# Will this change to a Trainium2 kernel pass its check?

The kernel runs 4 model parts in a row (aimv2, gmlpb, mamba370, rnnt) on the 8 cores of one Trainium2 chip. It is written with Tile and Bass and kept as a source tree under src/, which a build step joins into one file. The check builds it, runs it in the instruction-level simulator with the race detector on, and compares the outputs with a reference. The source before the change passes.

## The change

~~~diff
--- a/src/aimv2/config.py
+++ b/src/aimv2/config.py
@@ -1,6 +1,5 @@
-from src.common.dims import A, AB, ABC, B, C, D
-T, DIM, HID, HEADS = 1280, 1024, 2816, 8
-SCALE, EPS = 0.088388348, 1e-5
+from src.common.dims import A, AB, B, C, D
+T, DIM, SCALE = 1280, 1024, 0.088388348
 TILES = 10
 CHUNKS = [(0, 512, 3), (512, 512, 7), (1024, 256, 9)]
 BLOCKS = [(0, 512), (512, 512), (1024, 256)]
@@ -8,6 +7,5 @@
 GROUPS = [(0, 4), (4, 4), (8, 2)]
 CLASSES = [(0, 0, 480, "send1a", 0, 8, 0, A), (0, 480, 32, "send1a", 0, 8, A, B), (1, 0, 256, "send1a", 0, 8, AB, C),
            (1, 256, 256, "send1b", 0, 4, 0, D), (2, 0, 256, "send1b", 4, 4, 0, D)]
-GROUP_TOKENS = [(0, ABC), (ABC, D)]
 HID_GROUPS = [(0, 3), (3, 3), (6, 3), (9, 3), (12, 3), (15, 3), (18, 3), (21, 1)]
 
--- a/src/gmlpb/dense_out.py
+++ b/src/gmlpb/dense_out.py
@@ -1,4 +1,3 @@
-from src.aimv2.down import first_sums
 from src.common.dims import ABC, ALU
 from src.common.pe import warm
 from src.common.section import finished, section
@@ -28,5 +27,5 @@
         warm(k, k.bank[4], 8)
         finished(k, "send4", (dve, norm_in(k, c, k.bank[6])))
         tap_diagonals(k)
-        first_sums(k, 1, k.bank[7], 8)
+        warm(k, k.bank[4], 10)
 
--- a/src/mamba370/config.py
+++ b/src/mamba370/config.py
@@ -1,4 +1,4 @@
 T, DIM, INNER, HEADS, HEAD = 512, 1024, 2048, 4, 64
-Z, VAL, PUT, GET, DT = 0, 256, 512, 640, 768
+Z, VAL, DT = 0, 256, 768
 BEHIND = [(0, 384), (384, 256), (640, 128)]
 
--- a/src/mamba370/sequence.py
+++ b/src/mamba370/sequence.py
@@ -1,4 +1,4 @@
-from src.aimv2.down import first_out, rest_sums
+from src.aimv2.down import first_out, first_sums, rest_sums
 from src.common.pe import Feed, warm
 from src.common.section import behind, finished, section
 from src.mamba370 import link
@@ -16,12 +16,11 @@
         ready = step_sizes(k, k.bank[6])
         k.pe.hold(nc.sync)
         k.stream.issue("rback0")
+        rows = biases(k, k.io[0])
+        k.stream.issue("mwo10")
         nc.scalar.preload_act_table_set(EXP)
         p.tile(2, nc.vector, k.dve)
         ready = softplus(k, ready)
-        k.dve.hold(nc.sync, first_out(k, 1, k.bank[7]))
-        rows = biases(k, k.io[0])
-        k.stream.issue("mwo10")
         p.tile(3, nc.scalar, k.act)
         p.tile(0, nc.vector, k.dve)
         mix = Mix(k, [k.bank[5], k.bank[6]], running_sum(k, ready, k.bank[6], k.bank[0]))
@@ -36,14 +35,14 @@
         got, copied = link.links(k, [(k.dve, p.u[3]), (k.act, mix.rows), *p.evac.values()], [k.bank[1], k.bank[2], k.bank[0]])
         p.conv(1)
         finished(k, "pre", (k.pe, k.pe.n))
-        k.dve.hold(nc.tensor, mix.columns)
-        p.gate(0, k.bank[7])
         mix.spread(2)
+        first_sums(k, 1, k.bank[7], 8)
         mix.fade(1)
         mix.join(0)
         k.dve.hold(nc.tensor, got)
         k.act.hold(nc.tensor, copied)
         vd = link.values(k, p.u[1], k.bank[1])
+        gated = p.gate(0, k.bank[2])
         mix.acc = k.bank[3:5]
         mix.product(0, vd)
         mix.fade(2)
@@ -51,6 +50,7 @@
         mix.join(1)
         mix.product(1, vd)
         mix.fade(3)
+        k.dve.hold(nc.tensor, gated)
         p.gate(1, k.bank[2])
         k.stream.release("wf", k.pe, k.pe.n)
         k.stream.issue("mwo11")
@@ -64,6 +64,7 @@
         finished(k, ["rrow", "bo", "bmd"], (k.io[0], rows))
         finished(k, "send5_0", (k.pool, first))
         finished(k, "send5_1", (k.dve, end))
+        first_out(k, 1, k.bank[7])
         behind(k)
         Feed(rest_sums(k, k.bank[0], 0, 8)).drain()
 
--- a/src/rnnt/config.py
+++ b/src/rnnt/config.py
@@ -1,3 +1,2 @@
-DIM, GATES, MLP = 512, 1536, 2048
-EPS = 1e-5
+DIM, GATES = 512, 1536
 
--- a/src/rnnt/plan.py
+++ b/src/rnnt/plan.py
@@ -1,8 +1,9 @@
+from src.common.arena import EXTRA
 from src.common.arena import WORK as W
 from src.common.dims import A, BF16, F32, STEPS
 from src.rnnt.config import DIM, GATES
 PLAN = {
-    "rrow": (W, [1, GATES], BF16),
+    "rrow": (EXTRA + 1024, [1, GATES], BF16),
     "rxT": (W + 41760, [128, 4, A], BF16),
     "drive": (W + 42272, [128, 2, DIM], BF16),
     "trT": (W + 45344, [128, STEPS + 1, 128], BF16),
@@ -11,8 +12,8 @@
     "hb": (W + 49184, [128, 128], BF16),
     **{n: (W + 49440 + 512 * i, [128, 128], F32) for i, n in enumerate(("rg", "zg", "ng", "rn", "rn2", "zh", "omz", "nt"))},
     "trC": (W + 53536, [128, 4, 64], BF16),
-    "bo": (W + 3072, [128, 128], BF16),
-    "bmd": (W + 3328, [128, 128], BF16),
+    "bo": (EXTRA + 4096, [128, 128], BF16),
+    "bmd": (EXTRA + 4352, [128, 128], BF16),
     "x3": (W + 54048, [128, 2, 128], F32),
     "rhn": (W + 55072, [128, 2, 128], BF16),
     "rhT": (W + 55584, [128, 4, 64], BF16),
~~~

## Review

The change moves first_sums and first_out, moves rrow, bo and bmd to EXTRA, and reorders gate and biases. What does src/mamba370/sequence.py hold before the change, and in what order?

~~~text
$ cat -n src/mamba370/sequence.py | sed -n '1,80p'
1	from src.aimv2.down import first_out, rest_sums
2	from src.common.pe import Feed, warm
3	from src.common.section import behind, finished, section
4	from src.mamba370 import link
5	from src.mamba370.mix import Mix
6	from src.mamba370.project import Project, in_order
7	from src.mamba370.steps import running_sum, softplus, step_sizes
8	from src.rnnt.loads import biases
9	EXP = "exp_and_others"
10	def sequence(k):
11	    nc = k.nc
12	    with section(k, "mamba_sequence"):
13	        p = Project(k, k.bank[1:3], k.bank[3:5])
14	        for lane, c in in_order(k):
15	            lane.hold(nc.tensor, c)
16	        ready = step_sizes(k, k.bank[6])
17	        k.pe.hold(nc.sync)
18	        k.stream.issue("rback0")
19	        nc.scalar.preload_act_table_set(EXP)
20	        p.tile(2, nc.vector, k.dve)
21	        ready = softplus(k, ready)
22	        k.dve.hold(nc.sync, first_out(k, 1, k.bank[7]))
23	        rows = biases(k, k.io[0])
24	        k.stream.issue("mwo10")
25	        p.tile(3, nc.scalar, k.act)
26	        p.tile(0, nc.vector, k.dve)
27	        mix = Mix(k, [k.bank[5], k.bank[6]], running_sum(k, ready, k.bank[6], k.bank[0]))
28	        k.pool.hold(nc.tensor)
29	        p.conv(2)
30	        p.tile(1, nc.scalar, k.act)
31	        mix.spread(0)
32	        p.conv(3)
33	        mix.fade(0)
34	        mix.spread(1)
35	        p.conv(0)
36	        got, copied = link.links(k, [(k.dve, p.u[3]), (k.act, mix.rows), *p.evac.values()], [k.bank[1], k.bank[2], k.bank[0]])
37	        p.conv(1)
38	        finished(k, "pre", (k.pe, k.pe.n))
39	        k.dve.hold(nc.tensor, mix.columns)
40	        p.gate(0, k.bank[7])
41	        mix.spread(2)
42	        mix.fade(1)
43	        mix.join(0)
44	        k.dve.hold(nc.tensor, got)
45	        k.act.hold(nc.tensor, copied)
46	        vd = link.values(k, p.u[1], k.bank[1])
47	        mix.acc = k.bank[3:5]
48	        mix.product(0, vd)
49	        mix.fade(2)
50	        mix.spread(3)
51	        mix.join(1)
52	        mix.product(1, vd)
53	        mix.fade(3)
54	        p.gate(1, k.bank[2])
55	        k.stream.release("wf", k.pe, k.pe.n)
56	        k.stream.issue("mwo11")
57	        mix.join(2)
58	        first = mix.finish(0, nc.gpsimd, k.pool)
59	        mix.product(2, vd)
60	        warm(k, k.bank[0], 4)
61	        mix.join(3)
62	        mix.product(3, vd)
63	        end = mix.finish(1, nc.vector, k.dve)
64	        finished(k, ["rrow", "bo", "bmd"], (k.io[0], rows))
65	        finished(k, "send5_0", (k.pool, first))
66	        finished(k, "send5_1", (k.dve, end))
67	        behind(k)
68	        Feed(rest_sums(k, k.bank[0], 0, 8)).drain()
~~~

Lines 22 to 26 show that first_out with bank 7 stands before biases, and the hold on nc.sync uses its result; line 40 gives bank 7 to p.gate. What do first_sums, first_out and rest_sums read, write and wait for?

~~~text
$ cat -n src/aimv2/down.py | sed -n '1,80p'
1	from src.common.dims import ABC, ALU, D
2	from src.common.section import finished
3	TILES = 22
4	def first_sums(k, n, bank, lo=0, hi=TILES, last_use=False):
5	    nc = k.nc
6	    for f in range(lo, hi):
7	        k.stream.ready(nc.tensor, f"down{n}{f // 8}")
8	        last = nc.tensor.matmul(bank[0:ABC, :], k["hid"][:, f, 0:ABC], k[f"down{n}{f // 8}"][:, f % 8, :], start=f == 0, stop=f == TILES - 1)
9	    return k.pe(last)
10	def first_out(k, n, bank):
11	    k.pe.hold(k.nc.vector)
12	    cols = slice(512 * n, 512 * n + 512)
13	    c = k.dve(k.nc.vector.tensor_tensor(k["y0_0"][:, cols], bank[0:ABC, :], k["x1_0"][:, cols], ALU.add))
14	    finished(k, "y0_0", (k.dve, c))
15	    return c
16	def rest_sums(k, bank, lo, hi):
17	    nc = k.nc
18	    for f in range(lo, hi):
19	        for n in range(2):
20	            k.stream.ready(nc.tensor, f"down{n}{f // 8}")
21	            last = nc.tensor.matmul(bank[D * n:D * n + D, :], k["hid"][:, f, ABC:ABC + D], k[f"down{n}{f // 8}"][:, f % 8, :], start=f == 0, stop=f == TILES - 1)
22	        if f == hi - 1:
23	            k.pe(last)
24	        if f % 2:
25	            yield
26	def rest_out(k, bank):
27	    k.pe.hold(k.nc.vector)
28	    finished(k, "y0_1", (k.dve, k.dve(k.nc.vector.tensor_tensor(k["y0_1"][:], bank[:], k["x1_1"][:], ALU.add))))
~~~

Hazards so far: bytes of EXTRA shared with others, bank 7 accumulation left open longer, and lost waits before biases. Which tiles lie in EXTRA?

~~~text
$ grep -rnE 'EXTRA|\bRECV\b|TOTAL' src
src/aimv2/plan.py:2:from src.common.arena import CONST, EXTRA, RECV
src/aimv2/plan.py:23:    "send1a": (RECV + 14848, [128, 8, ABC], BF16),
src/aimv2/plan.py:24:    "send1b": (EXTRA + 6144, [128, 8, D], BF16),
src/aimv2/plan.py:28:    "recv1a": (RECV, [128, 8, ABC], BF16),
src/aimv2/plan.py:29:    "recv1b": (RECV + 1536, [128, 8, D], BF16),
src/common/arena.py:4:TOTAL = 206 * KB
src/common/arena.py:6:RECV = 6 * KB
src/common/arena.py:11:EXTRA = RING + SLOT * SLOTS
src/common/arena.py:15:        self.slab = nc.alloc_sbuf_tensor("arena", [128, TOTAL], mybir.dt.uint8)
src/gmlpb/plan.py:1:from src.common.arena import EXTRA, RECV
src/gmlpb/plan.py:5:WPP = [W + 12352, W + 13888, W + 16640, W + 18176, *(EXTRA + 1536 * i for i in range(4))]
src/gmlpb/plan.py:22:    "recv2": (RECV + 2560, [ABC, CORES, 192], BF16),
src/gmlpb/plan.py:23:    "recv3_0": (RECV + 5632, [ABC, CORES, ABC], BF16),
src/gmlpb/plan.py:24:    "recv3_1": (RECV + 7168, [ABC, CORES, ABC], BF16),
src/mamba370/plan.py:1:from src.common.arena import EXTRA, RECV
src/mamba370/plan.py:11:    "recv4": (RECV + 8704, [128, CORES, 4, AB], BF16),
src/mamba370/plan.py:16:    **{n: (EXTRA + 64 * i, [128, 4, 4], F32) for i, n in enumerate(("xb", "ab", "da", "runp"))},
src/mamba370/plan.py:17:    "parts": (EXTRA + 256, [128, 4, 12], BF16),
src/mamba370/plan.py:34:    "send5_0": (EXTRA + 6144, [128, CORES, AB], BF16),
src/mamba370/plan.py:35:    "send5_1": (EXTRA + 7168, [128, CORES, AB], BF16),
src/mamba370/plan.py:36:    "recv5_0": (RECV + 12800, [128, CORES, AB], BF16),
src/mamba370/plan.py:37:    "recv5_1": (RECV + 13824, [128, CORES, AB], BF16),
~~~

The tiles in EXTRA are send1b at 6144, four WPP slots at 0, 1536, 3072 and 4608, the mamba tiles at 0 to 256 and above, and send5_0 and send5_1 at 6144 and 7168. The new rrow, 1024 to 4096, meets the first three WPP slots. Which gmlpb tile takes WPP, and what is its size?

~~~text
$ cat -n src/gmlpb/plan.py | sed -n '1,60p'
1	from src.common.arena import EXTRA, RECV
2	from src.common.arena import WORK as W
3	from src.common.dims import ABC, BF16, CORES, F32
4	from src.gmlpb.config import DIM, HALF, T
5	WPP = [W + 12352, W + 13888, W + 16640, W + 18176, *(EXTRA + 1536 * i for i in range(4))]
6	PLAN = {
7	    **{f"wpp{i}": (WPP[i], [ABC, CORES, ABC], BF16) for i in range(8)},
8	    "y1": (W + 15552, [ABC, DIM], BF16),
9	    "wposT": (W + 20480, [ABC, CORES, T], BF16),
10	    "gs": (W + 41728, [ABC, HALF], BF16),
11	    "bs": (W + 44800, [ABC, HALF], BF16),
12	    "brow": (W + 47872, [128, HALF], BF16),
13	    "gxn": (W + 50976, [ABC, DIM], BF16),
14	    "ghT": (W + 52000, [128, 4, ABC], BF16),
15	    "gstats": (W + 52768, [ABC, 32], F32),
16	    "gv": (W + 52896, [ABC, HALF], BF16),
17	    "send3_0": (W + 52896, [ABC, CORES, ABC], BF16),
18	    "send3_1": (W + 54432, [ABC, CORES, ABC], BF16),
19	    "prod": (W + 55968, [ABC, 16, ABC], BF16),
20	    "gvn": (W + 59040, [ABC, HALF], BF16),
21	    "uT": (W + 62112, [ABC, 16, ABC], BF16),
22	    "recv2": (RECV + 2560, [ABC, CORES, 192], BF16),
23	    "recv3_0": (RECV + 5632, [ABC, CORES, ABC], BF16),
24	    "recv3_1": (RECV + 7168, [ABC, CORES, ABC], BF16),
25	}
~~~

wpp4 to wpp7 stand at EXTRA plus 0, 1536, 3072 and 4608, and xb, ab, da, runp and parts begin at EXTRA plus 0 to 256, below 1024. The new rrow covers wpp bytes, so the release of wpp4 to wpp6 decides. How do section, finished and behind order a new tile after the old one?

~~~text
$ cat -n src/common/section.py | sed -n '1,80p'
1	from contextlib import contextmanager
2	@contextmanager
3	def section(k, name):
4	    for lane in k.lanes:
5	        lane.restart()
6	    k.stream.restart()
7	    k.used, k.early, done = {}, {}, {}
8	    with k.tc.tile_critical(name=name, done=done):
9	        yield
10	        ends = [(lane, lane.n) for lane in k.lanes if lane.n and lane not in k.loose]
11	        for tensor_name, tensor in k.used.items():
12	            for lane, count in k.early.get(tensor_name, ends):
13	                done.setdefault((lane.sem, count), []).append(tensor[:])
14	        for lane in k.lanes:
15	            if lane.n:
16	                done.setdefault((lane.sem, lane.n), [])
17	    k.used = None
18	def finished(k, names, *at):
19	    for n in [names] if isinstance(names, str) else names:
20	        k.early[n] = at
21	def behind(k):
22	    t = k["scrap"]
23	    k.dve(k.nc.vector.memset(t[0:1, 0:1], 0.0))
24	    k.act(k.nc.scalar.copy(t[32:33, 0:1], k["eps"][32:33, :]))
25	    if k.pool.n:
26	        k.pool.hold(k.nc.gpsimd)
27	        k.pool(k.nc.gpsimd.memset(t[64:65, 0:1], 0.0))
~~~

Who writes or reads bank 7, in all of src/?

~~~text
$ grep -rnE 'bank\[7\]|BANK\b|bank\[[0-9]:[0-9]?\]|k\.bank\b[^\[]' src
src/aimv2/dense.py:21:        turn.tiles(k.bank[4:6])
src/aimv2/dense.py:29:                vectors.turn(k, k.bank[6:8])
src/aimv2/dense.py:51:        done = dense_in.second_half(k, ready, k.bank[0:3])
src/aimv2/dense.py:63:        turn.tiles(k.bank[0:2])
src/aimv2/attention.py:18:        norm = Norm(k, k.bank[0:2])
src/aimv2/attention.py:32:        warm(k, k.bank[7], 8)
src/aimv2/attention.py:34:        scores = Scores(k, k.bank[6:8], norm.copied)
src/aimv2/attention.py:60:        attend = Attend(k, scores, [k.bank[b] for b in (2, 3, 6, 7)], k.bank[4:6])
src/aimv2/attention.py:67:        scores.ring = Ring(k.bank[0:2])
src/gmlpb/dense_out.py:31:        first_sums(k, 1, k.bank[7], 8)
src/gmlpb/spatial.py:30:        first_sums(k, 1, k.bank[7], 0, 8)
src/mamba370/sequence.py:13:        p = Project(k, k.bank[1:3], k.bank[3:5])
src/mamba370/sequence.py:22:        k.dve.hold(nc.sync, first_out(k, 1, k.bank[7]))
src/mamba370/sequence.py:40:        p.gate(0, k.bank[7])
src/mamba370/sequence.py:47:        mix.acc = k.bank[3:5]
src/rnnt/drive.py:7:    view, c = flip(k, k.bank[7], k["y2"][0:A, 0:512], A, 4)
src/rnnt/mlp.py:6:BANK = (7, 0)
src/rnnt/mlp.py:12:            out, cols = k.bank[BANK[h]][32 * j:32 * j + 32, 0:128], slice(128 * j, 128 * j + 128)
src/rnnt/mlp.py:21:    dve(nc.vector.tensor_tensor(x3[:, h, :], k.bank[BANK[h]][:, 0:128], k["bo"][:], ALU.add))
src/rnnt/mlp.py:45:    ps = k.bank[7][:].bitcast(BF16)
~~~

Bank 7 goes to p.gate, first_sums, first_out, flip and rnnt mlp, and in aimv2 to attention and dense. What does aimv2/plan.py place in WORK, mainly hid, x1_0, y0_0 and what lies under the old rrow at WORK plus 0?

~~~text
$ cat -n src/aimv2/plan.py | sed -n '1,50p'
1	from src.aimv2.config import DIM, T, TILES
2	from src.common.arena import CONST, EXTRA, RECV
3	from src.common.arena import WORK as W
4	from src.common.dims import ABC, BF16, D, F32, OWN
5	XN, PT = 4, 8
6	PLAN = {
7	    "hT": (W, [128, 8, T], BF16),
8	    "wqkv": (W + 20480, [128, 8, 3, 128], BF16),
9	    "qT": (W + 26624, [128, T], BF16),
10	    "kT": (W + 29184, [128, T], BF16),
11	    "v": (W + 31744, [128, 10, 132], BF16),
12	    "garows": (W + 34400, [8, 128], BF16),
13	    "ga": (W + 34400 + 256, [128, 8], F32),
14	    "stats1": (W + 34688, [128, 2, 16], F32),
15	    "junk": (W + 34816, [128, DIM], BF16),
16	    **{f"xn{i}": (W + 36864 + 2048 * i, [128, DIM], BF16) for i in range(XN)},
17	    **{f"xt{i}": (W + 45056 + 2048 * i, [128, DIM], BF16) for i in range(TILES)},
18	    **{f"pT{i}": (W + 38912 + 1024 * i, [128, 512], BF16) for i in range(PT)},
19	    "diag": (W + 47104, [128, 4, 128], BF16),
20	    "nmb0": (W + 48128, [128, 512], BF16),
21	    "nmb1": (W + 49152, [128, 512], BF16),
22	    "mixn": (W + 50176, [128, 4, 128], BF16),
23	    "send1a": (RECV + 14848, [128, 8, ABC], BF16),
24	    "send1b": (EXTRA + 6144, [128, 8, D], BF16),
25	    "mx": (CONST + 5216, [128, 10, 4], F32),
26	    "nm": (CONST + 5376, [128, 10], F32),
27	    "rinv": (CONST + 5440, [128, 12], F32),
28	    "recv1a": (RECV, [128, 8, ABC], BF16),
29	    "recv1b": (RECV + 1536, [128, 8, D], BF16),
30	    "x1_0": (W, [ABC, DIM], F32),
31	    "x1_1": (W + 4096, [128, 512], F32),
32	    "h2_0": (W + 6144, [ABC, DIM], BF16),
33	    "h2_1": (W + 8192, [128, 512], BF16),
34	    "h2T": (W + 9216, [128, 8, OWN], BF16),
35	    "y0_0": (W + 12352, [ABC, DIM], BF16),
36	    "y0_1": (W + 14400, [128, 512], BF16),
37	    "stats2": (W + 15424, [128, 16], F32),
38	    "hid": (W + 32768, [128, 22, OWN], BF16),
39	    "sg0": (W + 39808, [128, 3, OWN], BF16),
40	    "sg1": (W + 40768, [128, 3, OWN], BF16),
41	    "xo_0": (W + 59136, [ABC, DIM], BF16),
42	    "xo_1": (W + 61184, [128, 512], BF16),
43	    "gm_0": (W + 62208, [ABC, DIM], BF16),
44	    "gm_1": (W + 64256, [128, 512], BF16),
45	}
~~~

x1_0 lies at WORK plus 0 to 4096, hid starts at WORK plus 32768, and the old rrow took x1_0 bytes, which is why the hold on nc.sync stood there; now x1_0 lives to the end. What do p.tile, p.conv and p.gate in project.py do with banks, holds and return values, since the change now uses the result of gate?

~~~text
$ cat -n src/mamba370/project.py | sed -n '1,80p'
1	from src.common.dims import A, AB, ACT, ALU, CORES, STEPS
2	from src.common.lanes import Ring
3	from src.mamba370.config import VAL, Z
4	def in_order(k):
5	    nc, recv, hT = k.nc, k["recv4"], k["mhT"]
6	    k.pool(nc.gpsimd.memset(k["pre"][:, :, 0:4], 0.0))
7	    ready = []
8	    for t, (engine, lane) in enumerate(((nc.vector, k.dve), (nc.scalar, k.act), (nc.vector, k.dve), (nc.scalar, k.act))):
9	        copy = engine.copy if engine is nc.scalar else engine.tensor_copy
10	        ready.append((lane, lane(copy(hT[:, t, 0:480].rearrange("p (i c j) -> p i c j", i=STEPS, c=CORES), recv[:, :, t, 0:A].rearrange("p c (i j) -> p i c j", i=STEPS)))))
11	    ready.append((k.dve, k.dve(nc.vector.tensor_copy(hT[:, :, 480:512].rearrange("p k (c j) -> p k c j", c=CORES), recv[:, :, :, A:AB].rearrange("p c k j -> p k c j")))))
12	    return ready
13	class Project:
14	    def __init__(self, k, banks, conv_banks):
15	        self.k, self.ring, self.conv_ring, self.evac, self.turned = k, Ring(banks), Ring(conv_banks), {}, 0
16	        self.u, self.last = {}, {}
17	    def dense(self, bank, lo, m):
18	        k = self.k
19	        for kt in range(4):
20	            last = k.nc.tensor.matmul(bank[0:m, :], k["wf"][:, kt, lo:lo + m], k["mhT"][:, kt, :], start=kt == 0, stop=kt == 3)
21	        return k.pe(last)
22	    def tile(self, f, engine, lane):
23	        k, bank = self.k, self.ring.take(self.k.nc.tensor)
24	        c = self.dense(bank, VAL + 128 * f, 128)
25	        k.pe.hold(engine, c)
26	        copy = engine.copy if engine is k.nc.scalar else engine.tensor_copy
27	        n = lane(copy(k["pre"][:, f, 4:516], bank[:]))
28	        self.ring.give((lane, n))
29	        self.evac[f] = (lane, n)
30	    def conv(self, f):
31	        k, nc, bank = self.k, self.k.nc, self.conv_ring.take(self.k.nc.tensor)
32	        lane, n = self.evac[f]
33	        lane.hold(nc.tensor, n)
34	        for j in range(4):
35	            last = nc.tensor.matmul(bank[:], k["dtap"][:, 4 * f + j, :], k["pre"][:, f, 1 + j:513 + j], start=j == 0, stop=j == 3)
36	        self.u[f] = self.silu(k["u"][:, f, :], bank, k.pe(last))
37	        self.conv_ring.give((k.dve, self.u[f]))
38	    def gate(self, f, bank):
39	        c = self.dense(bank, Z + 128 * f, 128)
40	        return self.silu(self.k["zs"][:, f, :], bank, c)
41	    def silu(self, out, bank, ready):
42	        k, th = self.k, self.k[f"th{self.turned % 2}"]
43	        k.pe.hold(k.nc.scalar, ready)
44	        k.dve.hold(k.nc.scalar, self.last.get(self.turned % 2, 0))
45	        c = k.act(k.nc.scalar.activation(th[:], bank[:], ACT.Tanh))
46	        k.act.hold(k.nc.vector, c)
47	        self.last[self.turned % 2] = n = k.dve(k.nc.vector.scalar_tensor_tensor(out, th[:], 1.0, bank[:], ALU.add, ALU.mult))
48	        self.turned += 1
49	        return n
~~~

In project.py gate returns the DVE count of silu, line 39 to 49, so gated is a valid count for the hold before gate(1); silu uses th0 and th1 in turn. Still open is the dropped hold of mix.columns on nc.tensor. What do spread, columns, rows, fade, join and product in mix.py guard?

~~~text
$ cat -n src/mamba370/mix.py | sed -n '1,80p'
1	from src.common.dims import A, AB, ACT, ALU, CORES, STEPS
2	from src.mamba370.config import BEHIND, HEAD
3	class Mix:
4	    def __init__(self, k, banks, sums):
5	        self.k, self.banks, (self.rows, self.columns) = k, banks, sums
6	        self.scaled, self.read, self.exp, self.joined = {}, {}, {}, {}
7	    def spread(self, h):
8	        k, nc = self.k, self.k.nc
9	        bank = self.banks[h % 2]
10	        k.act.hold(nc.tensor, self.exp[h - 2][1] if h > 1 else self.rows)
11	        k.dve.hold(nc.tensor, self.columns)
12	        c = k.pe(nc.tensor.matmul(bank[:], k["heads"][:, h:h + 1].to_broadcast([12, 128]), k["run3"][:], start=True, stop=True))
13	        self.scaled[h] = (bank, c)
14	    def fade(self, h):
15	        k, nc, rc, i = self.k, self.k.nc, self.k["runc"], h % 2
16	        bank, c = self.scaled[h]
17	        k.pe.hold(nc.vector, c)
18	        k.dve.hold(nc.vector, self.columns)
19	        k.dve.hold(nc.scalar, self.columns)
20	        if h:
21	            k.act.hold(nc.vector, self.exp[h - 1][0])
22	        for a in range(4):
23	            last = nc.vector.tensor_scalar(k["dg"][:, a, :], bank[:, 128 * a:128 * a + 128], rc[:, a, h:h + 1], 0.0, ALU.add, ALU.min)
24	        n = k.dve(last)
25	        k.pe.hold(nc.scalar, c)
26	        k.dve.hold(nc.scalar, max(n, self.joined.get(h - 2, 0)))
27	        diag = k.act(nc.scalar.activation(k[f"fdd{i}"][:], k["dg"][:], ACT.Exp))
28	        for a, (lo, cols) in enumerate(BEHIND):
29	            last = nc.scalar.activation(k[f"fdo{i}"][:, lo:lo + cols], bank[:, 128 * a + 128:512], ACT.Exp, bias=rc[:, a, h:h + 1])
30	        self.exp[h] = (diag, k.act(last))
31	    def join(self, h):
32	        k, nc, i = self.k, self.k.nc, h % 2
33	        k.act.hold(nc.vector, self.exp[h][1])
34	        if h > 1:
35	            k.pe.hold(nc.vector, self.read[h - 2])
36	        k.dve(nc.vector.tensor_tensor(k[f"ltd{i}"][:], k[f"fdd{i}"][:], k["gtd"][:], ALU.mult))
37	        self.joined[h] = k.dve(nc.vector.tensor_tensor(k[f"lto{i}"][:], k[f"fdo{i}"][:], k["gto"][:], ALU.mult))
38	    def product(self, h, ready):
39	        k, nc, i = self.k, self.k.nc, h % 2
40	        out = self.acc[h // 2][HEAD * i:HEAD * i + HEAD, :]
41	        k.dve.hold(nc.tensor, max(self.joined[h], ready))
42	        for a in range(4):
43	            last = nc.tensor.matmul(out[:, 128 * a:128 * a + 128], k["vd"][:, a, h, :], k[f"ltd{i}"][:, a, :], start=a == 0, stop=False, skip_group_check=True)
44	            if a < 3:
45	                lo, cols = BEHIND[a]
46	                last = nc.tensor.matmul(out[:, 128 * a + 128:512], k["vd"][:, a, h, :], k[f"lto{i}"][:, lo:lo + cols], start=False, stop=a == 2, skip_group_check=True)
47	        self.read[h] = k.pe(last)
48	    def finish(self, f, engine, lane):
49	        k, nc, mix, send, zs = self.k, self.k.nc, self.k["mix"], self.k[f"send5_{f}"], self.k["zs"]
50	        k.pe.hold(nc.vector, self.read[2 * f + 1])
51	        if f:
52	            k.pool.hold(nc.vector)
53	        c = k.dve(nc.vector.scalar_tensor_tensor(mix[:], k["u"][:, f, :], k["skip"][:, f:f + 1], self.acc[f][:], ALU.mult, ALU.add))
54	        k.dve.hold(engine, c)
55	        view = lambda t: t.rearrange("p (i c j) -> p c i j", i=STEPS, c=CORES)
56	        lane(engine.tensor_tensor(send[:, :, 0:A].rearrange("p c (i j) -> p c i j", i=STEPS), view(mix[:, 0:480]), view(zs[:, f, 0:480]), ALU.mult))
57	        view = lambda t: t.rearrange("p (c j) -> p c j", c=CORES)
58	        return lane(engine.tensor_tensor(send[:, :, A:AB], view(mix[:, 480:512]), view(zs[:, f, 480:512]), ALU.mult))
~~~

In mix.py spread itself holds columns on nc.tensor. How do link.links and link.values order the banks 1, 2 and 0 which gate(0) now follows in bank 2?

~~~text
$ cat -n src/mamba370/link.py | sed -n '1,60p'
1	from src.common.dims import ALU, BF16
2	from src.mamba370.config import BEHIND, T
3	def values(k, ready, bank):
4	    nc, pe, dve = k.nc, k.pe, k.dve
5	    dve.hold(nc.tensor, ready)
6	    ps = bank[:].bitcast(BF16)
7	    for r in range(4):
8	        for f in range(2):
9	            last = nc.tensor.transpose(ps[:, 256 * r + 128 * f:256 * r + 128 * f + 128], k["u"][:, f, 128 * r:128 * r + 128], k["ident"][:])
10	    pe.hold(nc.vector, pe(last))
11	    dve.hold(nc.vector)
12	    dt = k["dtc"][:].rearrange("p r h -> p (r h)").unsqueeze(2).to_broadcast([128, 16, 64])
13	    return dve(nc.vector.tensor_tensor(k["vd"][:].rearrange("p r h e -> p (r h) e"), ps.rearrange("p (g e) -> p g e", e=64), dt, ALU.mult))
14	def links(k, ready, banks):
15	    nc, pe, dve, act = k.nc, k.pe, k.dve, k.act
16	    for lane, c in ready:
17	        lane.hold(nc.tensor, c)
18	    places = ((banks[0], 0), (banks[1], 0), (banks[2], 0), (banks[1], 384))
19	    counts = {}
20	    for a in (0, 2, 1, 3):
21	        bank, at = places[a]
22	        t0 = 128 * a
23	        counts[a] = pe(nc.tensor.matmul(bank[:, at:at + T - t0], k["u"][:, 2, t0:t0 + 128], k["u"][:, 3, t0:T], start=True, stop=True))
24	    for a in (0, 2, 1, 3):
25	        bank, at = places[a]
26	        pe.hold(nc.vector, counts[3] if a == 1 else counts[a])
27	        last = dve(nc.vector.tensor_tensor(k["gtd"][:, a, :], bank[:, at:at + 128], k["causal"][:], ALU.mult))
28	    dve.hold(nc.scalar, last)
29	    for a in range(3):
30	        bank, at = places[a]
31	        lo, n = BEHIND[a]
32	        copied = act(nc.scalar.copy(k["gto"][:, lo:lo + n], bank[:, at + 128:at + 128 + n]))
33	    return last, copied
~~~

What do the docs say of done in tile_critical?

~~~text
$ grep -rnE 'done=|done dict|`done`|not covered|uncovered|covers|covered' docs
(library or docs, not printed)
~~~

The grep pointed to 02-tile.md lines 118 to 160 for done. What waits does Tile put for a section with done when its memory overlaps tiles of earlier sections?

~~~text
$ cat -n docs/trainium-docs/programming-models/02-tile.md | sed -n '116,170p'
(library or docs, not printed)
~~~

For a section with done=, 02-tile.md (lines 153 and 154) has Tile delay a body instruction until prior work on its own tensors is over, and keep in order, outside bodies and at their edges, the uses of tensors that alloc_sbuf_tensor_at put on common bytes under distinct names (tensors with a self-built SBTensorHandle excepted). Nothing read leaves a firing hazard. Does the check of the changed kernel agree?

## Verdict

1. The change moves the rest of bank 7's sum from gmlpb/dense_out.py into mamba_sequence, first_out to a later place in that section, gate(0) to bank 2, and rrow, bo and bmd to EXTRA.
2. Memory: old rrow lay on x1_0, guarded by the DVE hold on nc.sync. New tiles take EXTRA 1024 to 4608. wpp4 to wpp6 lie there, but are ordered at section edges as aliases. parts ends at 256+4*12*2=352; send5_0 starts at 6144.
3. Bank 7: the grep shows no user between spatial.py line 30 and the new sums. first_out holds nc.vector on the latest PE count, and behind follows, so the section's ends cover the read before the flip in drive.py.
4. Bank 2: links' readers are held by got and copied before gate(0); gated is held before gate(1).
5. Dropped columns hold: spread holds columns on nc.tensor itself (mix.py line 11).
6. join(0) needs gtd and gto: conv(1)'s tanh follows links on nc.scalar, and silu holds nc.vector on it. finish reads zs after a later DVE count.
7. The heaviest risk, EXTRA bytes, is ordered.

Forecast: passes.

## The check

~~~text
tile_stack_aimv2_gmlpb_mamba370_rnnt.py: 50 modules, 1965 lines
Relative error of output 0 in the simulator: 3.386e-03
Relative error of output 1 in the simulator: 5.365e-03
Relative error of output 2 in the simulator: 7.184e-03
Relative error of output 3 in the simulator: 8.459e-03
1 passed
~~~

## What the pass rests on

The changed kernel passes with all four outputs close, so the answer held. Bank 2 for gate(0) keeps bank 7 intact until the late first_out. Which output of outs carries y0_0 in schedule.py, so that a lost sum can be named?

~~~text
$ cat -n src/schedule.py | sed -n '36,47p'
36	    exchange.send(k, *[(k[f"recv5_{f}"][:], k[f"send5_{f}"][:], "R p S l -> S p R l") for f in range(2)])
37	    last(k)
38	    arrived = k.nc.gpsimd.tensor_copy(k["ghalf"][0:1, 0:1], k["sq"][0:1, 0, 0, 0:1])
39	    with k.tc.issue_after(arrived.ins):
40	        y1, first = outputs.gather(k, ("y1_all", k["y1"][:]), ("y0_first", k["y0_0"][:]))
41	    y2, = outputs.gather(k, ("y2_all", k["y2"][:]))
42	    rest, = outputs.gather(k, ("y0_rest", k["y0_1"][:]))
43	    outputs.store(k, outs[1], y1, ABC)
44	    outputs.store(k, outs[0], first, ABC)
45	    outputs.store(k, outs[2], y2, AB)
46	    outputs.store_last(k, outs[0], rest)
47	    outputs.store_halves(k, outs[3], outputs.gather_halves(k, k["y3"]))
~~~

What do lines 35 to 67 of the changed sequence.py say, so that the line of gate(0) and its place between first_sums and first_out are exact?

~~~text
$ cat -n src/mamba370/sequence.py | sed -n '33,69p'
33	        mix.spread(1)
34	        p.conv(0)
35	        got, copied = link.links(k, [(k.dve, p.u[3]), (k.act, mix.rows), *p.evac.values()], [k.bank[1], k.bank[2], k.bank[0]])
36	        p.conv(1)
37	        finished(k, "pre", (k.pe, k.pe.n))
38	        mix.spread(2)
39	        first_sums(k, 1, k.bank[7], 8)
40	        mix.fade(1)
41	        mix.join(0)
42	        k.dve.hold(nc.tensor, got)
43	        k.act.hold(nc.tensor, copied)
44	        vd = link.values(k, p.u[1], k.bank[1])
45	        gated = p.gate(0, k.bank[2])
46	        mix.acc = k.bank[3:5]
47	        mix.product(0, vd)
48	        mix.fade(2)
49	        mix.spread(3)
50	        mix.join(1)
51	        mix.product(1, vd)
52	        mix.fade(3)
53	        k.dve.hold(nc.tensor, gated)
54	        p.gate(1, k.bank[2])
55	        k.stream.release("wf", k.pe, k.pe.n)
56	        k.stream.issue("mwo11")
57	        mix.join(2)
58	        first = mix.finish(0, nc.gpsimd, k.pool)
59	        mix.product(2, vd)
60	        warm(k, k.bank[0], 4)
61	        mix.join(3)
62	        mix.product(3, vd)
63	        end = mix.finish(1, nc.vector, k.dve)
64	        finished(k, ["rrow", "bo", "bmd"], (k.io[0], rows))
65	        finished(k, "send5_0", (k.pool, first))
66	        finished(k, "send5_1", (k.dve, end))
67	        first_out(k, 1, k.bank[7])
68	        behind(k)
69	        Feed(rest_sums(k, k.bank[0], 0, 8)).drain()
~~~

schedule.py lines 44 and 46 store outs[0] from y0_0 and y0_1, and sequence.py line 45 stands between first_sums at line 39 and first_out at line 67, so bank 7 holds a finished sum while gate(0) runs. Does output 0 go wrong when gate(0) takes bank 7 again, while outputs 1 to 3 keep their errors?

The choice of bank 2 for gate(0) at sequence.py line 45 keeps the finished down sum in bank 7 from line 39 until first_out reads it at line 67. With bank 7, as before the change, dense starts a new accumulation with start=True and overwrites all 512 columns of the bank on the same engine. first_out still waits for the latest PE count, so no race is expected: it should add gate values to x1_0, and y0_0 columns 512 to 1023 should be wrong.

~~~diff
--- a/src/mamba370/sequence.py
+++ b/src/mamba370/sequence.py
@@ -42,7 +42,7 @@
         k.dve.hold(nc.tensor, got)
         k.act.hold(nc.tensor, copied)
         vd = link.values(k, p.u[1], k.bank[1])
-        gated = p.gate(0, k.bank[2])
+        gated = p.gate(0, k.bank[7])
         mix.acc = k.bank[3:5]
         mix.product(0, vd)
         mix.fade(2)
~~~

Wrong values are likely: output 0 alone should fail its comparison, since half of y0_0 should get gate values in place of the down sum; outputs 1 to 3 should keep their errors, and neither a race nor a deadlock should be reported.

~~~text
tile_stack_aimv2_gmlpb_mamba370_rnnt.py: 50 modules, 1965 lines
Relative error of output 0 in the simulator: 3.599e-01
Relative error of output 1 in the simulator: 5.365e-03
Relative error of output 2 in the simulator: 7.184e-03
Relative error of output 3 in the simulator: 8.459e-03
E   AssertionError: relative error 3.598958e-01 > 2e-2 in output 0
E   assert 0.3598958215490869 < 0.02
1 failed
~~~

## Why

In src/mamba370/sequence.py the changed kernel completes the down sum in bank 7 with first_sums at line 39 and reads it with first_out at line 67. Between them gate(0), at line 45, writes bank 2, so the sum survives. Putting gate(0) back in bank 7 raised output 0's relative error from 3.386e-03 to 3.599e-01, while outputs 1 to 3 kept their errors and the run reported no race. The runs do not isolate the move of rrow, bo and bmd to EXTRA, nor the hold on gated before gate(1). In these kernels, output 0 held where first_out read bank 7 before gate(0) wrote it, or where gate(0) used bank 2, and failed where gate(0) wrote bank 7 between first_sums and first_out.

Read before the verdict: src/mamba370/sequence.py:1-80, src/aimv2/down.py:1-80, src/gmlpb/plan.py:1-60, src/common/section.py:1-80, src/aimv2/plan.py:1-50, src/mamba370/project.py:1-80, src/mamba370/mix.py:1-80, src/mamba370/link.py:1-60, docs/trainium-docs/programming-models/02-tile.md:116-170.
